# Will this change to a Trainium2 kernel pass its check?

The kernel runs 3 model parts in a row (pe, gru, lumina) on the 8 cores of one Trainium2 chip. It is written with Tile and Bass and kept as a source tree under src/, which a build step joins into one file. The check builds it, runs it in the instruction-level simulator with the race detector on, and compares the outputs with a reference. The source before the change passes.

## The change

~~~diff
--- a/src/lumina/mod.py
+++ b/src/lumina/mod.py
@@ -4,19 +4,20 @@
 from src.lumina import config as c
 AF = mybir.ActivationFunctionType
 ALU = mybir.AluOpType
-def product(nc, a, t, k, s, stream, tk):
-    pe = nc.tensor
-    stream.need(pe, tk["cond"])
-    s.ct.up(pe.transpose(a.bank_bf(2, 12), t["lvrow"][:, :], k.ident[0:12, 0:12]))
-    s.cs.wait(pe, 1)
-    for ch in range(c.K):
-        stream.need(pe, tk["w_mod"][ch // 4])
+def turn_cond(nc, a, t, k, s, stream, tk):
+    stream.need(nc.tensor, tk["cond"])
+    s.ct.up(nc.tensor.transpose(a.bank_bf(6, 12), t["lvrow"][:, :], k.ident[0:12, 0:12]))
+def product(nc, a, t, s, stream, tk, chunks):
+    s.cs.wait(nc.tensor, 1)
+    for ch in chunks:
+        stream.need(nc.tensor, tk["w_mod"][ch // 4])
         for n in range(3):
-            last = pe.matmul(a.bank(7, c.W, rows=slice(32 * n, 32 * n + 1)), lhsT=t["condb"][:, ch : ch + 1], rhs=t["w_mod"][:, ch, c.W * n : c.W * n + c.W], start=ch == 0, stop=ch == c.K - 1)
-    s.md.up(last)
+            last = nc.tensor.matmul(a.bank(7, c.W, rows=slice(32 * n, 32 * n + 1)), lhsT=t["condb"][:, ch : ch + 1], rhs=t["w_mod"][:, ch, c.W * n : c.W * n + c.W], start=ch == 0, stop=ch == c.K - 1)
+    if ch == c.K - 1:
+        s.md.up(last)
 def silu(nc, a, t, s):
     s.ct.wait(nc.scalar, 1)
-    s.cs.up(nc.scalar.activation(t["condb"][:, :], a.bank_bf(2, 12), AF.Silu))
+    s.cs.up(nc.scalar.activation(t["condb"][:, :], a.bank_bf(6, 12), AF.Silu))
 def add_bias(nc, a, t, s, stream, tk):
     s.md.wait(nc.vector, 1)
     for n in range(3):
--- a/src/pe/attention.py
+++ b/src/pe/attention.py
@@ -17,7 +17,6 @@
     if n == 0:
         s.ro.wait(nc.tensor, 12)
         s.nq.wait(nc.tensor, 3)
-        s.fr.wait(nc.tensor, 6)
         s.ht.wait(nc.tensor, 10)
     if n == 1:
         s.t1.wait(nc.tensor, 6)
--- a/src/pe/back.py
+++ b/src/pe/back.py
@@ -4,22 +4,23 @@
 from src.pe import ln_m, load, proj
 def section(tc, a, t, k, ins, stream, tk):
     nc = tc.nc
-    s = Sems(tc, "pb", own="h2 mv fin", pe="vt ct md pj fm tr", act="vec cs", dve="xa st ag fi fo hr", pool="gm bb pp px ve rs xm")
+    s = Sems(tc, "pb", own="h2 mv fin", pe="vt ct md pj fm tr", act="vec cs", dve="xa st ag fi fo hr", pool="gm bb ve rs xm")
     done = {}
     a.used.clear()
     with tc.tile_critical(name="pe_back", done=done):
         ln_m.vectors(nc, a, t, k, s, stream, tk)
-        mod.product(nc, a, t, k, s, stream, tk)
         proj.project(nc, a, t, s, "g")
         proj.project(nc, a, t, s, "e")
+        mod.turn_cond(nc, a, t, k, s, stream, tk)
+        mod.product(nc, a, t, s, stream, tk, range(6))
         ln_m.transpose(nc, a, t, k, s, "g")
         ln_m.fold_mix(nc, a, t, k, s)
+        mod.product(nc, a, t, s, stream, tk, range(6, 12))
         ln_m.transpose(nc, a, t, k, s, "e")
         ln_m.store_vectors(nc, a, t, s)
         mod.silu(nc, a, t, s)
         for own in "ge":
             ln_m.store(nc, a, t, s, nc.scalar, own)
-        mod.add_bias(nc, a, t, s, stream, tk)
         for n in range(2):
             proj.add(nc, a, t, s, "g", n)
             ln_m.stats(nc, t, s, "g", n)
@@ -32,7 +33,7 @@
         ln_m.store(nc, a, t, s, nc.vector, "g")
         ln_m.normalize(nc, t, s, "e")
         ln_m.store(nc, a, t, s, nc.vector, "e")
-        proj.prepare(nc, t, s, stream, tk)
+        mod.add_bias(nc, a, t, s, stream, tk)
         ln_m.prepare(nc, t, s)
         for own in "ge":
             ln_m.rstd(nc, t, k, s, own)
--- a/src/pe/front.py
+++ b/src/pe/front.py
@@ -16,7 +16,7 @@
 def section(tc, a, t, k, ins, stream):
     nc = tc.nc
     s = Sems(tc, "pf", own="ws fin", pe="bm tr ct pj rt nr pv st2 po fl", act="be ht cd cs qb nq vv ex",
-             dve="vec st ag hr t1 qc ro sq nk kb cl fm rc nd", pool="ve rs fr wo")
+             dve="vec st ag hr t1 qc ro sq nk kb cl fm rc nd", pool="ve rs wo pp px")
     done = {}
     a.used.clear()
     with tc.tile_critical(name="pe_front", done=done):
@@ -25,7 +25,6 @@
         tk |= load.second(nc, t, ins, stream, tk)
         for i in range(c.TILES):
             ln_a.rstd(nc, t, k, s, i)
-        qkv.frame(nc, t, s)
         for op, i in steps(PE):
             if op == "T":
                 ln_a.transpose(nc, a, t, k, s, i)
@@ -85,6 +84,7 @@
         tk["w_down"] = load.down(nc, t, ins, stream, 1)
         tk |= l_load.modulation(nc, t, ins, stream)
         proj.fold_scale(nc, t, s, stream, tk)
+        proj.prepare(nc, t, s, stream, tk)
         close(nc, a, s, done, "dve act pe pool")
     return tk
 
--- a/src/pe/ln_m.py
+++ b/src/pe/ln_m.py
@@ -79,7 +79,6 @@
             for f in range(2):
                 scale(nc, t, s, eng, 4 * f + j, t["h2T"][:, 4 * f + j, 96:160], a.bank_bf(3 - j // 2, 64, at=128 * (j % 2) + 64 * f))
 def prepare(nc, t, s):
-    s.px.wait(nc.gpsimd, 2)
     for own in "ge":
         s.bb.up(nc.gpsimd.tensor_tensor(out=t["bb_" + own][:, :], in0=bc(t, own, 2), in1=bc(t, own, 3), op=ALU.mult))
 def residual(nc, t, s):
--- a/src/pe/load.py
+++ b/src/pe/load.py
@@ -22,9 +22,9 @@
 def own_rows(nc, t, ins, pid):
     g = ins["pe_x"][c.FIRST :, :].rearrange("(t s) d -> t s d", t=c.STEPS)
     for s in range(c.STEPS):
-        nc.sync.dma_start(out=t["xo_g"][16 * s : 16 * s + 16, :], in_=g[s, bass.ds(pid * 16, 16), :])
+        nc.scalar.dma_start(out=t["xo_g"][16 * s : 16 * s + 16, :], in_=g[s, bass.ds(pid * 16, 16), :])
     for n in range(2):
-        nc.sync.dma_start(out=t["xo_e"][64 * n : 64 * n + 64, :], in_=ins["pe_x"][bass.ds(pid * 64, 64), 512 * n : 512 * n + 512])
+        nc.scalar.dma_start(out=t["xo_e"][64 * n : 64 * n + 64, :], in_=ins["pe_x"][bass.ds(pid * 64, 64), 512 * n : 512 * n + 512])
 def second(nc, t, ins, stream, tk):
     k = {}
     for ticket in tk["w"] + tk["cs"] + tk["gb"] + tk["bqk"] + [tk["bv"]]:
--- a/src/pe/out.py
+++ b/src/pe/out.py
@@ -6,7 +6,7 @@
     return [(buf[:, :], t["y_g"][:, :], "R (t i) f -> S (t R i) f", {"t": 6})]
 def sends_e(t, buf):
     return [(buf[:, :], t["y_e"][:, :], "R (n m) f -> S (R m) (n f)", {"n": 2})]
-def store(nc, bufs, out):
-    return (nc.sync.dma_start(out=out[c.FIRST :, :], in_=bufs[0][:, :]),
-            nc.sync.dma_start(out=out[0 : c.FIRST, :], in_=bufs[1][:, :]))
+def store(nc, bufs, out, here):
+    return (nc.sync.dma_start(out=out[c.FIRST :, :], in_=bufs[0][:, :], cond=here),
+            nc.sync.dma_start(out=out[0 : c.FIRST, :], in_=bufs[1][:, :], cond=here))
 
--- a/src/pe/plan.py
+++ b/src/pe/plan.py
@@ -35,6 +35,8 @@
     "V": ("D", 14336, (128, 10, 192), BF),
     "bvrow": ("D", 18176, (1, 128), BF),
     "bvraw": ("D", 18432, (1, 128), BF),
+    "tmp_g": ("D", 4096, (96, 1024), F32),
+    "tmp_e": ("D", 25600, (128, 512), F32),
     "sq0": ("D", 25600, (128, 512), BF),
     "sq1": ("D", 26624, (128, 512), BF),
     "rope_tmp": ("D", 32768, (128, 2, 512), BF),
--- a/src/pe/proj.py
+++ b/src/pe/proj.py
@@ -6,7 +6,6 @@
     return t["bc_" + own][0 : OWN[own], j, :]
 def fold_scale(nc, t, s, stream, tk):
     s.ro.wait(nc.gpsimd, 12)
-    s.fr.wait(nc.gpsimd, 6)
     stream.need(nc.gpsimd, tk["bc"][0])
     for ch in range(c.K):
         stream.need(nc.gpsimd, tk["w_o"][ch // 4])
@@ -16,7 +15,7 @@
     for ticket in tk["bc"] + tk["bc_e"]:
         stream.need(pool, ticket)
     for own in "ge":
-        tmp, xb = t["bb_" + own][:, :], t["xb_" + own][:, :]
+        tmp, xb = t["tmp_" + own][:, :], t["xb_" + own][:, :]
         s.pp.up(pool.tensor_tensor(out=tmp, in0=bc(t, own, 0), in1=bc(t, own, 1), op=ALU.mult))
         s.pp.wait(pool, s.pp.count())
         s.px.up(pool.tensor_tensor(out=xb, in0=t["xo_" + own][:, :], in1=tmp, op=ALU.add))
@@ -33,7 +32,6 @@
         s.pj.up(last)
 def add(nc, a, t, s, own, n=0):
     s.pj.wait(nc.vector, n + 1 if own == "g" else 3)
-    s.px.wait(nc.vector, 1 if own == "g" else 2)
     rows, cols = slice(0, OWN[own]), slice(512 * n, 512 * n + 512)
     xb = t["xb_" + own][:, cols]
     s.xa.up(nc.vector.tensor_tensor(out=xb, in0=a.bank(n if own == "g" else 2, rows=rows), in1=xb, op=ALU.add))
--- a/src/pe/qkv.py
+++ b/src/pe/qkv.py
@@ -6,12 +6,11 @@
 def unit(m):
     at, n = c.GROUPS[m // 2]
     return (0 if m % 2 else 1), at, n, ("QA", "QB") if m % 2 else ("KA", "KB")
-def frame(nc, t, s):
-    s.rs.wait(nc.gpsimd, c.TILES)
-    jobs = [(name, slice(half, half + 64), 0.0) for name, half in (("QA", 64), ("QB", 0), ("KA", 64), ("KB", 0))]
-    for name, rows, value in jobs + [("KA", slice(64, 65), 1.0), ("KB", slice(0, 1), 1.0)]:
-        s.fr.wait(nc.gpsimd, s.fr.count())
-        s.fr.up(nc.gpsimd.memset(t[name][rows, :], value))
+def frame(nc, t):
+    for name, half in (("QA", 64), ("QB", 0), ("KA", 64), ("KB", 0)):
+        nc.vector.memset(t[name][half : half + 64, :], 0.0)
+    for name, row in (("KA", 64), ("KB", 0)):
+        nc.vector.memset(t[name][row : row + 1, :], 1.0)
 def duplicate(nc, t, s, stream, tk, j):
     for ticket in tk["cs"][3 * j : 3 * j + 3]:
         stream.need(nc.scalar, ticket)
@@ -88,7 +87,6 @@
         s.nk.up(nc.vector.tensor_reduce(out=t["ksm"][:, m // 2 : m // 2 + 1], in_=a.bank(2 + m % 2, n), axis=mybir.AxisListType.X, op=ALU.max))
     else:
         s.nr.wait(nc.scalar, m + 1)
-        s.fr.wait(nc.scalar, 6)
         for h, name in enumerate(names):
             row = slice(64 - 64 * h, 65 - 64 * h)
             last = nc.scalar.activation(t[name][row, at : at + n], a.bank(2 + m % 2, n, rows=row), AF.Copy, scale=-c.HEAD / 2 * MARGIN)
--- a/src/schedule.py
+++ b/src/schedule.py
@@ -9,7 +9,7 @@
 from src.lumina import out as l_out
 from src.lumina.plan import EARLY as LUMINA_EARLY
 from src.lumina.plan import PLAN as LUMINA_PLAN
-from src.pe import attention_true_max, back, front, load, mlp_section
+from src.pe import attention_true_max, back, front, load, mlp_section, qkv
 from src.pe import out as pe_out
 from src.pe.plan import PLAN as PE_PLAN
 def run(tc, ins, outs):
@@ -21,15 +21,16 @@
     a.place(LUMINA_EARLY)
     a.place(GRU_PLAN)
     a.place(LUMINA_PLAN)
+    load.own_rows(nc, t, ins, nc.scalar.partition_id())
     nc.vector.memset(t["ones"][:, :], 1.0)
     nc.vector.memset(t["V"][:, :, 64:128], 1.0)
     k.early(nc)
+    qkv.frame(nc, t)
     stream = Stream(tc)
     def before_mix():
         tk = front.section(tc, a, t, k, ins, stream)
         tc.no_sync_barrier()
         attention_true_max.again(tc, a, t, k)
-        load.own_rows(nc, t, ins, pid)
         k.late(nc)
         return tk
     tk = exchange.scatter(tc, [(t["recv_g"][:, :, :], t["send_g"][:, :, :]), (t["recv_e"][:, :, :], t["send_e"][:, :, :])], body=before_mix)
@@ -45,7 +46,7 @@
     exchange.scatter(tc, [(t["lrecv"][:, :, :, :], t["lsend"][:, :, :, :])], "R p n S i -> S p n R i")
     sections.project(tc, a, t, k, stream, tk)
     arrived = exchange.gather(tc, t["lh2_all"][:, :, :, :], t["lh2_own"][:, :, :], "R p q i -> S p R q i")
-    for store in (*pe_out.store(nc, y0, outs[0]), nc.sync.dma_start(out=outs[1][:, :], in_=y1[:, :])):
+    for store in (*pe_out.store(nc, y0, outs[0], pid == 0), nc.sync.dma_start(out=outs[1][:, :], in_=y1[:, :], cond=pid == 0)):
         order.behind(tc, store, arrived, "output stores run beside lumina's MLP, not beside its exchanges")
     sections.feed_forward(tc, a, t, k, stream, tk)
     exchange.scatter(tc, [(t["lpr"][:, u, :], t[f"lps{u}"][:, :]) for u in range(2)], "R (S i) f -> S (R i) f")
~~~

## Review

The diff moves memsets, row loads, the pool's preparation and the modulation product. The diff adds tmp_g at D 4096 and tmp_e at D 25600 in src/pe/plan.py. Which tiles share those bytes with tmp_g, tmp_e and the xo and xb tiles?

~~~text
$ cat -n src/pe/plan.py | sed -n '1,65p'
1	from src.common.arena import BF, F32, I32
2	PLAN = {
3	    "x": ("A", 0, (128, 10, 1024), BF),
4	    "hT": ("A", 20480, (128, 8, 1280), BF),
5	    "wraw": ("A", 40960, (128, 3, 8, 128), BF),
6	    "wqkv": ("A", 47104, (128, 3, 8, 128), BF),
7	    "hrow0": ("A", 53248, (128, 1024), BF),
8	    "hrow1": ("A", 55296, (128, 1024), BF),
9	    "hrow2": ("D", 30720, (128, 1024), BF),
10	    "qk0": ("A", 57344, (128, 2, 1280), BF),
11	    "csrow": ("A", 62464, (128, 2, 10, 32), BF),
12	    "w_down": ("A", 0, (128, 32, 1024), BF),
13	    "w_up0": ("B", 0, (128, 8, 2048), BF),
14	    "w_up1": ("B", 32768, (128, 8, 2048), BF),
15	    "w_o": ("C", 0, (128, 8, 1024), BF),
16	    "csdup": ("D", 19456, (128, 2, 10, 128), BF),
17	    "vec": ("D", 3136, (128, 48), F32),
18	    "gain": ("D", 3328, (128, 8), F32),
19	    "bqk": ("D", 3872, (128, 2), BF),
20	    "gb_a": ("D", 3424, (128, 2, 8), BF),
21	    "mv": ("D", 3456, (128, 16, 2), F32),
22	    "rs": ("D", 3584, (128, 16), F32),
23	    "beff": ("D", 3648, (128, 4), F32),
24	    "raw": ("D", 3680, (128, 2, 12), F32),
25	    "ksm": ("D", 3776, (128, 8), F32),
26	    "fm": ("D", 3808, (128, 8), F32),
27	    "flag": ("D", 3840, (1, 1), I32),
28	    "fmx": ("D", 2912, (128, 2, 3), F32),
29	    "cosT": ("D", 4096, (128, 1280), BF),
30	    "sinT": ("D", 6656, (128, 1280), BF),
31	    "QA": ("D", 9216, (128, 1280), BF),
32	    "QB": ("D", 11776, (128, 1280), BF),
33	    "KA": ("D", 28160, (128, 1280), BF),
34	    "KB": ("D", 61440, (128, 1280), BF),
35	    "V": ("D", 14336, (128, 10, 192), BF),
36	    "bvrow": ("D", 18176, (1, 128), BF),
37	    "bvraw": ("D", 18432, (1, 128), BF),
38	    "sq0": ("D", 25600, (128, 512), BF),
39	    "sq1": ("D", 26624, (128, 512), BF),
40	    "rope_tmp": ("D", 32768, (128, 2, 512), BF),
41	    "PT": ("D", 19456, (128, 3, 1024), BF),
42	    "nmx": ("D", 27648, (128, 10, 2), BF),
43	    "rc": ("D", 30720, (128, 2, 256), F32),
44	    "cl": ("D", 32768, (128, 2, 256), F32),
45	    "send_g": ("D", 34816, (128, 8, 96), BF),
46	    "send_e": ("D", 36352, (128, 8, 64), BF),
47	    "recv_g": ("D", 37376, (128, 8, 96), BF),
48	    "recv_e": ("D", 38912, (128, 8, 64), BF),
49	    "xo_g": ("D", 39936, (96, 1024), BF),
50	    "xo_e": ("D", 41984, (128, 512), BF),
51	    "bc_g": ("D", 43008, (128, 4, 1024), BF),
52	    "bc_e": ("D", 51200, (128, 4, 512), BF),
53	    "xb_g": ("D", 55296, (96, 1024), F32),
54	    "xb_e": ("D", 59392, (128, 512), F32),
55	    "h2T": ("D", 61440, (128, 8, 160), BF),
56	    "ones": ("D", 64000, (128, 128), BF),
57	    "vrow": ("D", 64256, (48, 128), BF),
58	    "hid": ("D", 4096, (128, 32, 160), BF),
59	    "bb_g": ("D", 19456, (96, 1024), F32),
60	    "bb_e": ("D", 23552, (128, 512), F32),
61	    "h2_g": ("D", 25600, (96, 1024), BF),
62	    "h2_e": ("D", 27648, (128, 512), BF),
63	    "y_g": ("D", 28672, (96, 1024), BF),
64	    "y_e": ("D", 30720, (128, 512), BF),
65	}
~~~

By the diff's places, tmp_g at D 4096 to 8192 lies over cosT and sinT of the listing, and tmp_e at D 25600 over sq0 and sq1. Which steps of the front section precede fold_scale?

~~~text
$ cat -n src/pe/front.py | sed -n '1,80p'
1	from src.common.sems import Sems, close
2	from src.common.warm import warm
3	from src.lumina import load as l_load
4	from src.pe import attention, ln_a, load, proj, qkv
5	from src.pe import config as c
6	PE = """H12 T0 H3 T1 H2 B K0 T2 Q0 V0 T3 V1 x0 y0 T4 c0 c1 c2 T5 K1 c3 c4 c5 Q1 T6 k0 q0 T7 k1 V2 x1 T8 q1 y1 V3 T9
7	        K2 V4 k2 Q2 x2 q2 y2"""
8	ACT = "T0 W T1 B K0 T2 Q0 D0 V0 T3 V1 D1 T4 c0 c1 c2 y0 T5 K1 c3 c4 c5 Q1 T6 T7 V2 T8 y1 V3 T9 K2 V4 Q2 y2"
9	DVE = """S0 G0 S1 N0 G1 S2 N1 A W G2 S3 N2 G3 S4 N3 G4 x0 y0 S5 N4 G5 X0 S6 N5 G6 S7 N6 G7 S8 N7 G8 S9 N8 G9 x1 y1
10	         k0 q0 N9 X1 k1 q1 x2 k2 X2 Z y2 q2"""
11	UNIT = {"K": lambda g: 2 * g, "Q": lambda g: 2 * g + 1}
12	NORM = {"x": "K", "y": "Q"}
13	def steps(order):
14	    for step in order.split():
15	        yield step[0], int(step[1:] or 0)
16	def section(tc, a, t, k, ins, stream):
17	    nc = tc.nc
18	    s = Sems(tc, "pf", own="ws fin", pe="bm tr ct pj rt nr pv st2 po fl", act="be ht cd cs qb nq vv ex",
19	             dve="vec st ag hr t1 qc ro sq nk kb cl fm rc nd", pool="ve rs fr wo")
20	    done = {}
21	    a.used.clear()
22	    with tc.tile_critical(name="pe_front", done=done):
23	        tk = load.first(nc, t, ins, stream)
24	        nc.scalar.preload_act_table_set("natural_log_exp_and_others")
25	        tk |= load.second(nc, t, ins, stream, tk)
26	        for i in range(c.TILES):
27	            ln_a.rstd(nc, t, k, s, i)
28	        qkv.frame(nc, t, s)
29	        for op, i in steps(PE):
30	            if op == "T":
31	                ln_a.transpose(nc, a, t, k, s, i)
32	            elif op == "B":
33	                ln_a.biases(nc, a, t, s, stream, tk)
34	            elif op == "H":
35	                warm(nc, a, t, i, 7)
36	            elif op in "xy":
37	                qkv.norms(nc, a, t, k, s, UNIT[NORM[op]](i))
38	            elif op == "c":
39	                qkv.table_block(nc, a, t, k, s, i)
40	            elif op == "V":
41	                qkv.values(nc, a, t, s, i)
42	            elif op in "KQ":
43	                qkv.project(nc, a, t, s, UNIT[op](i))
44	            else:
45	                qkv.rotate(nc, a, t, k, s, UNIT[op.upper()](i))
46	        for op, i in steps(ACT):
47	            if op == "D":
48	                qkv.duplicate(nc, t, s, stream, tk, i)
49	            elif op == "W":
50	                ln_a.scale_weights(nc, t, s, stream, tk, nc.scalar, range(3))
51	            elif op == "T":
52	                ln_a.evacuate(nc, a, t, s, i)
53	            elif op == "B":
54	                ln_a.store_biases(nc, a, t, s, stream, tk)
55	            elif op == "c":
56	                qkv.store_block(nc, a, t, s, i)
57	            elif op == "V":
58	                qkv.store_values(nc, a, t, s, i)
59	            elif op == "y":
60	                qkv.store_norms(nc, a, t, s, 2 * i + 1)
61	            else:
62	                qkv.add_bias(nc, a, t, s, UNIT[op](i))
63	        for op, i in steps(DVE):
64	            if op == "S":
65	                ln_a.stats(nc, t, s, stream, tk, i)
66	            elif op == "G":
67	                ln_a.aggregate(nc, t, s, i)
68	            elif op == "N":
69	                ln_a.normalize(nc, t, s, i)
70	            elif op in "xy":
71	                qkv.square(nc, t, s, UNIT[NORM[op]](i))
72	            elif op == "X":
73	                qkv.store_norms(nc, a, t, s, 2 * i)
74	            elif op == "Z":
75	                qkv.key_bound(nc, t, s)
76	            elif op == "A":
77	                ln_a.gain(nc, t, s, stream, tk)
78	            elif op == "W":
79	                ln_a.scale_weights(nc, t, s, stream, tk, nc.vector, range(3, 8))
80	            else:
~~~

The early hazards are those shared bytes. What does the end of the front section do before and after fold_scale?

~~~text
$ cat -n src/pe/front.py | sed -n '80,89p'
80	            else:
81	                qkv.combine(nc, a, t, s, UNIT[op.upper()](i))
82	        attention.programs(nc, a, t, k, s)
83	        s.vv.wait(nc.sync, 5)
84	        s.ro.wait(nc.sync, 12)
85	        tk["w_down"] = load.down(nc, t, ins, stream, 1)
86	        tk |= l_load.modulation(nc, t, ins, stream)
87	        proj.fold_scale(nc, t, s, stream, tk)
88	        close(nc, a, s, done, "dve act pe pool")
89	    return tk
~~~

Those lines put fold_scale last before close, after the attention programs, with a wait on ro at 12 and vv at 5 for sync loads. The preparation moves to the front. What does prepare wait for and write, and who read its results before the change?

~~~text
$ cat -n src/pe/proj.py | sed -n '1,39p'
1	from concourse import mybir
2	from src.pe import config as c
3	ALU = mybir.AluOpType
4	OWN = {"g": 96, "e": 128}
5	def bc(t, own, j):
6	    return t["bc_" + own][0 : OWN[own], j, :]
7	def fold_scale(nc, t, s, stream, tk):
8	    s.ro.wait(nc.gpsimd, 12)
9	    s.fr.wait(nc.gpsimd, 6)
10	    stream.need(nc.gpsimd, tk["bc"][0])
11	    for ch in range(c.K):
12	        stream.need(nc.gpsimd, tk["w_o"][ch // 4])
13	        s.wo.up(nc.gpsimd.tensor_tensor(out=t["w_o"][:, ch, :], in0=t["w_o"][:, ch, :], in1=t["bc_g"][:, 0, :], op=ALU.mult))
14	def prepare(nc, t, s, stream, tk):
15	    pool = nc.gpsimd
16	    for ticket in tk["bc"] + tk["bc_e"]:
17	        stream.need(pool, ticket)
18	    for own in "ge":
19	        tmp, xb = t["bb_" + own][:, :], t["xb_" + own][:, :]
20	        s.pp.up(pool.tensor_tensor(out=tmp, in0=bc(t, own, 0), in1=bc(t, own, 1), op=ALU.mult))
21	        s.pp.wait(pool, s.pp.count())
22	        s.px.up(pool.tensor_tensor(out=xb, in0=t["xo_" + own][:, :], in1=tmp, op=ALU.add))
23	def project(nc, a, t, s, own):
24	    if own == "g":
25	        for n in range(2):
26	            for ch in range(8):
27	                last = nc.tensor.matmul(a.bank(n, rows=slice(0, 96)), lhsT=t["recv_g"][:, ch, :], rhs=t["w_o"][:, ch, 512 * n : 512 * n + 512], start=ch == 0, stop=ch == 7)
28	            s.pj.up(last)
29	    else:
30	        for ch in range(8):
31	            for n in range(2):
32	                last = nc.tensor.matmul(a.bank(2, rows=slice(64 * n, 64 * n + 64)), lhsT=t["recv_e"][:, ch, :], rhs=t["w_o"][:, ch, 512 * n : 512 * n + 512], start=ch == 0, stop=ch == 7)
33	        s.pj.up(last)
34	def add(nc, a, t, s, own, n=0):
35	    s.pj.wait(nc.vector, n + 1 if own == "g" else 3)
36	    s.px.wait(nc.vector, 1 if own == "g" else 2)
37	    rows, cols = slice(0, OWN[own]), slice(512 * n, 512 * n + 512)
38	    xb = t["xb_" + own][:, cols]
39	    s.xa.up(nc.vector.tensor_tensor(out=xb, in0=a.bank(n if own == "g" else 2, rows=rows), in1=xb, op=ALU.add))
~~~

The preparation waits for the stream tickets, writes tmp from the bc tiles, waits for its own pp and writes xb from the xo tiles and tmp; px was waited for in proj.add. Its safety over cosT, sinT and sq0 hangs on fold_scale's ro wait at 12. Where do qkv's rotate, combine, square and norms read and write those tiles and increment ro?

~~~text
$ cat -n src/pe/qkv.py | sed -n '1,80p'
1	from concourse import mybir
2	from src.common import rope
3	from src.pe import config as c
4	AF = mybir.ActivationFunctionType
5	ALU = mybir.AluOpType
6	def unit(m):
7	    at, n = c.GROUPS[m // 2]
8	    return (0 if m % 2 else 1), at, n, ("QA", "QB") if m % 2 else ("KA", "KB")
9	def frame(nc, t, s):
10	    s.rs.wait(nc.gpsimd, c.TILES)
11	    jobs = [(name, slice(half, half + 64), 0.0) for name, half in (("QA", 64), ("QB", 0), ("KA", 64), ("KB", 0))]
12	    for name, rows, value in jobs + [("KA", slice(64, 65), 1.0), ("KB", slice(0, 1), 1.0)]:
13	        s.fr.wait(nc.gpsimd, s.fr.count())
14	        s.fr.up(nc.gpsimd.memset(t[name][rows, :], value))
15	def duplicate(nc, t, s, stream, tk, j):
16	    for ticket in tk["cs"][3 * j : 3 * j + 3]:
17	        stream.need(nc.scalar, ticket)
18	    for h in range(2):
19	        s.cd.up(rope.duplicate(nc, t["csrow"], t["csdup"], c.TILES, j, h))
20	def block(x):
21	    return x // 3, *((0, 4, 0), (512, 4, 4), (1024, 2, 8))[x % 3]
22	def table_block(nc, a, t, k, s, x):
23	    j, at, w, tile = block(x)
24	    s.cd.wait(nc.tensor, 2 * j + 2)
25	    s.cs.wait(nc.tensor, x - 1)
26	    for n in range(w):
27	        last = rope.transpose(nc, t["csdup"], j, tile + n, w, n, k.ident, a.bank(4 + x % 2, 128 * w))
28	    s.ct.up(last)
29	def store_block(nc, a, t, s, x):
30	    j, at, w, _ = block(x)
31	    s.ct.wait(nc.scalar, x + 1)
32	    s.cs.up(nc.scalar.copy(t[("cosT", "sinT")[j]][:, at : at + 128 * w], a.bank(4 + x % 2, 128 * w)))
33	def project(nc, a, t, s, m):
34	    col, at, n, _ = unit(m)
35	    s.ws.wait(nc.tensor, 8)
36	    s.ht.wait(nc.tensor, (at + n) // 128)
37	    s.nk.wait(nc.tensor, (m - 2) // 2 + 1 if m > 1 and m % 2 == 0 else 0)
38	    s.nq.wait(nc.tensor, (m - 2) // 2 + 1 if m > 1 and m % 2 else 0)
39	    ps = a.bank(2 + m % 2, n)
40	    for ch in range(c.K):
41	        last = nc.tensor.matmul(ps, lhsT=t["wqkv"][:, col, ch, :], rhs=t["hT"][:, ch, at : at + n], start=ch == 0, stop=ch == c.K - 1)
42	    s.pj.up(last)
43	def add_bias(nc, a, t, s, m):
44	    col, at, n, _ = unit(m)
45	    s.be.wait(nc.scalar, 2)
46	    s.pj.wait(nc.scalar, m + 1)
47	    s.qb.up(nc.scalar.activation(t["qk0"][:, col, at : at + n], a.bank(2 + m % 2, n), AF.Identity, bias=t["beff"][:, col : col + 1]))
48	def rotate(nc, a, t, k, s, m):
49	    col, at, n, _ = unit(m)
50	    s.qb.wait(nc.tensor, m + 1)
51	    s.cs.wait(nc.tensor, 6)
52	    s.t1.wait(nc.tensor, m - 1)
53	    s.rt.up(nc.tensor.matmul(a.bank(4 + m % 2, n), lhsT=k.rot, rhs=t["qk0"][:, col, at : at + n], start=True, stop=True))
54	def combine(nc, a, t, s, m):
55	    col, at, n, names = unit(m)
56	    cols = slice(at, at + n)
57	    q, tmp = t["qk0"][:, col, cols], t["rope_tmp"][:, m % 2, 0:n]
58	    s.cs.wait(nc.vector, 6)
59	    s.rt.wait(nc.vector, m + 1)
60	    s.t1.up(nc.vector.tensor_tensor(out=tmp, in0=a.bank(4 + m % 2, n), in1=t["sinT"][:, cols], op=ALU.mult))
61	    s.qc.up(nc.vector.tensor_tensor(out=q, in0=q, in1=t["cosT"][:, cols], op=ALU.mult))
62	    s.qc.wait(nc.vector, m + 1)
63	    for h, name in enumerate(names):
64	        rows = slice(64 * h, 64 * h + 64)
65	        s.ro.up(nc.vector.tensor_tensor(out=t[name][rows, cols], in0=q[rows], in1=tmp[rows], op=ALU.add))
66	MARGIN = 1 + 1 / 64
67	def square(nc, t, s, m):
68	    col, at, n, _ = unit(m)
69	    q = t["qk0"][:, col, at : at + n]
70	    s.qb.wait(nc.vector, m + 1)
71	    s.nr.wait(nc.vector, m - 1)
72	    s.sq.up(nc.vector.tensor_tensor(out=t[f"sq{m % 2}"][:, 0:n], in0=q, in1=q, op=ALU.mult))
73	def norms(nc, a, t, k, s, m):
74	    col, _, n, _ = unit(m)
75	    s.sq.wait(nc.tensor, m + 1)
76	    rhs = t[f"sq{m % 2}"][:, 0:n]
77	    if col:
78	        last = nc.tensor.matmul(a.bank(2 + m % 2, n), lhsT=k.head_mean, rhs=rhs, start=True, stop=True)
79	    else:
80	        for h in range(2):
~~~

The lines showed ro incremented by combine on nc.vector, while norms for m=5 reads sq1 on nc.tensor as the last PE step y2, after rotate q2; ro at 12 therefore does not itself follow that read. What do the rest of norms, store_norms and store_values wait for?

~~~text
$ cat -n src/pe/qkv.py | sed -n '77,121p'
77	    if col:
78	        last = nc.tensor.matmul(a.bank(2 + m % 2, n), lhsT=k.head_mean, rhs=rhs, start=True, stop=True)
79	    else:
80	        for h in range(2):
81	            row = slice(64 - 64 * h, 65 - 64 * h)
82	            last = nc.tensor.matmul(a.bank(2 + m % 2, n, rows=row), lhsT=k.head_mean[:, 64 * h : 64 * h + 1], rhs=rhs, start=True, stop=True)
83	    s.nr.up(last)
84	def store_norms(nc, a, t, s, m):
85	    col, at, n, names = unit(m)
86	    if col:
87	        s.nr.wait(nc.vector, m + 1)
88	        s.nk.up(nc.vector.tensor_reduce(out=t["ksm"][:, m // 2 : m // 2 + 1], in_=a.bank(2 + m % 2, n), axis=mybir.AxisListType.X, op=ALU.max))
89	    else:
90	        s.nr.wait(nc.scalar, m + 1)
91	        s.fr.wait(nc.scalar, 6)
92	        for h, name in enumerate(names):
93	            row = slice(64 - 64 * h, 65 - 64 * h)
94	            last = nc.scalar.activation(t[name][row, at : at + n], a.bank(2 + m % 2, n, rows=row), AF.Copy, scale=-c.HEAD / 2 * MARGIN)
95	        s.nq.up(last)
96	def key_bound(nc, t, s):
97	    v, x = nc.vector, t["ksm"]
98	    s.nk.wait(v, 3)
99	    s.kb.up(v.tensor_reduce(out=x[:, 4:5], in_=x[:, 0:3], axis=mybir.AxisListType.X, op=ALU.max))
100	    s.kb.wait(v, 1)
101	    for h in range(2):
102	        s.kb.up(v.tensor_copy(x[64 * h : 64 * h + 64, 5:6], x[64 - 64 * h : 128 - 64 * h, 4:5]))
103	    s.kb.wait(v, 3)
104	    s.kb.up(v.tensor_tensor(out=x[:, 6:7], in0=x[:, 4:5], in1=x[:, 5:6], op=ALU.max))
105	    s.kb.wait(v, 4)
106	    s.kb.up(v.tensor_scalar(x[:, 7:8], x[:, 6:7], -c.SCALE * c.HEAD / 2 * MARGIN, None, ALU.mult))
107	def values(nc, a, t, s, v):
108	    s.ws.wait(nc.tensor, 8)
109	    s.ht.wait(nc.tensor, 2 * v + 2)
110	    s.be.wait(nc.tensor, 3)
111	    s.vv.wait(nc.tensor, v - 1)
112	    for i in range(2):
113	        ps = a.bank(6 + v % 2, 128, at=128 * i)
114	        for ch in range(c.K):
115	            nc.tensor.matmul(ps, lhsT=t["hT"][:, ch, 128 * (2 * v + i) : 128 * (2 * v + i) + 128], rhs=t["wqkv"][:, 2, ch, :], start=ch == 0, stop=False)
116	        last = nc.tensor.matmul(ps, lhsT=t["ones"][0:1, :], rhs=t["bvrow"][:, :], start=False, stop=True)
117	    s.pv.up(last)
118	def store_values(nc, a, t, s, v):
119	    s.pv.wait(nc.scalar, v + 1)
120	    out = t["V"][:, 2 * v : 2 * v + 2, :].rearrange("p n (x d) -> p n x d", x=3)[:, :, 0::2, :]
121	    s.vv.up(nc.scalar.copy(out, a.bank(6 + v % 2, 256).rearrange("p (n x d) -> p n x d", n=2, x=2)))
~~~

The rest of qkv.py showed norms incrementing nr on nc.tensor and store_norms for y2 waiting on nr on nc.scalar; nothing there ties the pool to nr. The pool could also be held back by stream tickets whose loads are issued behind waits. Where do the bc, bc_e, w_o and xo loads stand, on which queues, and behind which waits?

~~~text
$ cat -n src/pe/load.py | sed -n '1,46p'
1	from concourse import bass
2	from src.common import rope
3	from src.pe import config as c
4	VECS = (("pe_g_m", 0, 8), ("pe_b_m", 8, 8), ("pe_b_up", 16, 32))
5	BC = ("pe_ls_a", "pe_b_o", "pe_ls_m", "pe_b_down")
6	def first(nc, t, ins, stream):
7	    k = {"w": [], "cs": []}
8	    sp, pool = nc.sync, nc.gpsimd
9	    x = ins["pe_x"].rearrange("(n p) d -> p n d", p=128)
10	    weights = {0: (1, "pe_w_k"), 1: (0, "pe_w_q"), 2: (2, "pe_w_v")}
11	    for i in range(c.TILES):
12	        k["x", i] = stream.load(sp, t["x"][:, i, :], x[:, i, :])
13	        if i in weights:
14	            m, name = weights[i]
15	            k["w"].append(stream.load(sp, t["wraw"][:, m, :, :], ins[name].rearrange("(p j) n -> p j n", j=8)))
16	        if i in (3, 4):
17	            k["cs"] += rope.load(stream, sp, ins[("pe_cos", "pe_sin")[i - 3]], t["csrow"], i - 3, ((0, 4), (512, 4), (1024, 2)))
18	    k["gb"] = [stream.load(pool, t["gb_a"][:, j, :], ins[name].rearrange("(p j) -> p j", j=8)) for j, name in enumerate(("pe_g_a", "pe_b_a"))]
19	    k["bqk"] = [stream.load(pool, t["bqk"][:, j : j + 1], ins[name].rearrange("(p o) -> p o", o=1)) for j, name in enumerate(("pe_b_q", "pe_b_k"))]
20	    k["bv"] = stream.load(pool, t["bvraw"][:, :], ins["pe_b_v"][:].partition_broadcast(1))
21	    return k
22	def own_rows(nc, t, ins, pid):
23	    g = ins["pe_x"][c.FIRST :, :].rearrange("(t s) d -> t s d", t=c.STEPS)
24	    for s in range(c.STEPS):
25	        nc.sync.dma_start(out=t["xo_g"][16 * s : 16 * s + 16, :], in_=g[s, bass.ds(pid * 16, 16), :])
26	    for n in range(2):
27	        nc.sync.dma_start(out=t["xo_e"][64 * n : 64 * n + 64, :], in_=ins["pe_x"][bass.ds(pid * 64, 64), 512 * n : 512 * n + 512])
28	def second(nc, t, ins, stream, tk):
29	    k = {}
30	    for ticket in tk["w"] + tk["cs"] + tk["gb"] + tk["bqk"] + [tk["bv"]]:
31	        stream.need(nc.sync, ticket)
32	    k["vec"] = [stream.load(nc.sync, t["vrow"][row : row + n, :], ins[name].rearrange("(c p) -> c p", p=128)) for name, row, n in VECS]
33	    k["bc"] = [stream.load(nc.sync, t["bc_g"][:, j, :], ins[name][:].partition_broadcast(128)) for j, name in enumerate(BC)]
34	    k["bc_e"] = []
35	    for n in range(2):
36	        for ticket in k["bc"]:
37	            stream.need(nc.sync, ticket)
38	        k["bc_e"].append(stream.load(nc.sync, t["bc_e"][64 * n : 64 * n + 64, :, :], t["bc_g"][64 * n : 64 * n + 64, :, 512 * n : 512 * n + 512]))
39	    w_o, w_up = (ins[n].rearrange("(c p) n -> p c n", p=128) for n in ("pe_w_o", "pe_w_up"))
40	    k["w_o"] = [stream.load(nc.sync, t["w_o"][:, 4 * m : 4 * m + 4, :], w_o[:, 4 * m : 4 * m + 4, :]) for m in range(2)]
41	    for half in range(2):
42	        k["w_up", half] = [stream.load(nc.sync, t[f"w_up{half}"][:, 2 * m : 2 * m + 2, :], w_up[:, 2 * m : 2 * m + 2, 2048 * half : 2048 * half + 2048]) for m in range(4)]
43	    return k
44	def down(nc, t, ins, stream, part):
45	    w = ins["pe_w_down"].rearrange("(c p) n -> p c n", p=128)
46	    return [stream.load(nc.sync, t["w_down"][:, 4 * m : 4 * m + 4, :], w[:, 4 * m : 4 * m + 4, :]) for m in range(4 * part, 4 * part + 4)]
~~~

In load.py the bc and w_o loads go on nc.sync without a wait on nr. So sq1 is open against tmp_e unless pool work before fold_scale waits. Which lines of src/ name nc.gpsimd or pool?

~~~text
$ grep -rnE 'gpsimd|pool' src
src/pe/proj.py:8:    s.ro.wait(nc.gpsimd, 12)
src/pe/proj.py:9:    s.fr.wait(nc.gpsimd, 6)
src/pe/proj.py:10:    stream.need(nc.gpsimd, tk["bc"][0])
src/pe/proj.py:12:        stream.need(nc.gpsimd, tk["w_o"][ch // 4])
src/pe/proj.py:13:        s.wo.up(nc.gpsimd.tensor_tensor(out=t["w_o"][:, ch, :], in0=t["w_o"][:, ch, :], in1=t["bc_g"][:, 0, :], op=ALU.mult))
src/pe/proj.py:15:    pool = nc.gpsimd
src/pe/proj.py:17:        stream.need(pool, ticket)
src/pe/proj.py:20:        s.pp.up(pool.tensor_tensor(out=tmp, in0=bc(t, own, 0), in1=bc(t, own, 1), op=ALU.mult))
src/pe/proj.py:21:        s.pp.wait(pool, s.pp.count())
src/pe/proj.py:22:        s.px.up(pool.tensor_tensor(out=xb, in0=t["xo_" + own][:, :], in1=tmp, op=ALU.add))
src/pe/front.py:19:             dve="vec st ag hr t1 qc ro sq nk kb cl fm rc nd", pool="ve rs fr wo")
src/pe/front.py:88:        close(nc, a, s, done, "dve act pe pool")
src/pe/ln_m.py:40:        s.ag.wait(nc.gpsimd, 1)
src/pe/ln_m.py:42:        s.fo.wait(nc.gpsimd, 2)
src/pe/ln_m.py:82:    s.px.wait(nc.gpsimd, 2)
src/pe/ln_m.py:84:        s.bb.up(nc.gpsimd.tensor_tensor(out=t["bb_" + own][:, :], in0=bc(t, own, 2), in1=bc(t, own, 3), op=ALU.mult))
src/pe/ln_m.py:87:        s.hr.wait(nc.gpsimd, 1 if own == "g" else 2)
src/pe/ln_m.py:88:        s.bb.wait(nc.gpsimd, 2)
src/pe/ln_m.py:89:        s.xm.up(nc.gpsimd.tensor_tensor(out=t["xb_" + own][:, :], in0=t["xb_" + own][:, :], in1=t["bb_" + own][:, :], op=ALU.add))
src/pe/ln_a.py:48:    s.ag.wait(nc.gpsimd, i + 1)
src/pe/back.py:7:    s = Sems(tc, "pb", own="h2 mv fin", pe="vt ct md pj fm tr", act="vec cs", dve="xa st ag fi fo hr", pool="gm bb pp px ve rs xm")
src/pe/back.py:39:        s.pj.wait(nc.gpsimd, 3)
src/pe/back.py:40:        s.gm.up(nc.gpsimd.memset(t["gh0"][:, :], 0.0))
src/pe/back.py:48:        close(nc, a, s, done, "dve act pe pool", [(s.mv, ["modv"]), (s.h2, ["h2T", 0, 3])])
src/pe/load.py:8:    sp, pool = nc.sync, nc.gpsimd
src/pe/load.py:18:    k["gb"] = [stream.load(pool, t["gb_a"][:, j, :], ins[name].rearrange("(p j) -> p j", j=8)) for j, name in enumerate(("pe_g_a", "pe_b_a"))]
src/pe/load.py:19:    k["bqk"] = [stream.load(pool, t["bqk"][:, j : j + 1], ins[name].rearrange("(p o) -> p o", o=1)) for j, name in enumerate(("pe_b_q", "pe_b_k"))]
src/pe/load.py:20:    k["bv"] = stream.load(pool, t["bvraw"][:, :], ins["pe_b_v"][:].partition_broadcast(1))
src/pe/qkv.py:10:    s.rs.wait(nc.gpsimd, c.TILES)
src/pe/qkv.py:13:        s.fr.wait(nc.gpsimd, s.fr.count())
src/pe/qkv.py:14:        s.fr.up(nc.gpsimd.memset(t[name][rows, :], value))
src/gru/recur.py:75:    s.hm.wait(nc.gpsimd, n + 1)
src/gru/recur.py:76:    s.hl.wait(nc.gpsimd, 2 * n + 2)
src/gru/recur.py:79:    s.kp.up(nc.gpsimd.tensor_copy(out, src))
src/gru/section.py:11:             pool="kp rs rv rp")
src/gru/section.py:80:        close(nc, a, s, done, "dve act pe pool", [(s.ho, ["hn_own"])], [every])
src/gru/out.py:25:    pool = nc.gpsimd
src/gru/out.py:27:        stream.need(pool, ticket)
src/gru/out.py:28:    s.kp.wait(pool, s.kp.count())
src/gru/out.py:29:    s.rs.up(pool.tensor_tensor(out=t["gyp"][:, :], in0=t["y_g"][0:64, 0:768], in1=t["gb_o"][:, :], op=ALU.add))
(52 lines in all)
~~~

The pool list of 52 lines was cut at 40. The tmp_e write against the sq1 read stays open on the lines read. The back section now transposes the condition into bank 6 and splits the bank 7 product around ln_m's transposes for g and fold_mix. Which banks do ln_m's vectors, transpose, fold_mix and stores use, and who waits for whom?

~~~text
$ cat -n src/pe/ln_m.py | sed -n '1,80p'
1	from concourse import mybir
2	from src.common import norm
3	from src.pe import config as c
4	from src.pe.proj import OWN, bc
5	AF = mybir.ActivationFunctionType
6	ALU = mybir.AluOpType
7	SLOT = {"g": 10, "e": 11}
8	def vectors(nc, a, t, k, s, stream, tk):
9	    for ticket in tk["vec"]:
10	        stream.need(nc.tensor, ticket)
11	    s.vt.up(nc.tensor.transpose(a.bank_bf(3, 48, at=64), t["vrow"][:, :], k.ident[0:48, 0:48]))
12	def store_vectors(nc, a, t, s):
13	    s.vt.wait(nc.scalar, 1)
14	    s.vec.up(nc.scalar.copy(t["vec"][:, :], a.bank_bf(3, 48, at=64)))
15	def mv(t, own):
16	    return t["mv"][0 : OWN[own], SLOT[own], :]
17	def rs(t, own):
18	    return t["rs"][0 : OWN[own], SLOT[own] : SLOT[own] + 1]
19	def stats(nc, t, s, own, n=0):
20	    s.xa.wait(nc.vector, n + 1 if own == "g" else 3)
21	    raw = t["raw"][0 : OWN[own], SLOT[own] - 10, 6 * n : 6 * n + 6]
22	    s.st.up(nc.vector.bn_stats(out=raw, in_=t["xb_" + own][:, 512 * n : 512 * n + 512]))
23	def aggregate(nc, t, s, own):
24	    parts = 2 if own == "g" else 1
25	    s.st.wait(nc.vector, 2 if own == "g" else 3)
26	    s.ag.up(nc.vector.bn_aggr(out=mv(t, own), in_=t["raw"][0 : OWN[own], SLOT[own] - 10, 0 : 6 * parts]))
27	    if own == "e":
28	        s.ag.wait(nc.vector, 2)
29	        s.fi.up(norm.fold_in(nc, mv(t, "e")))
30	def fold_mix(nc, a, t, k, s):
31	    s.fi.wait(nc.tensor, 1)
32	    s.fm.up(norm.fold_mix(nc, a.bank(3, 2), k.mix2, mv(t, "e")))
33	def fold_out(nc, a, t, s):
34	    s.fm.wait(nc.vector, 1)
35	    s.fo.up(nc.vector.tensor_copy(mv(t, "e"), a.bank(3, 2)))
36	    s.fo.wait(nc.vector, 1)
37	    s.fo.up(norm.fold_out(nc, mv(t, "e")))
38	def rstd(nc, t, k, s, own):
39	    if own == "g":
40	        s.ag.wait(nc.gpsimd, 1)
41	    else:
42	        s.fo.wait(nc.gpsimd, 2)
43	    s.rs.up(norm.rstd(nc, mv(t, own)[:, 1:2], rs(t, own), k.mhalf[0 : OWN[own], 0:1], c.EPS, s.ve, 1.0 if own == "g" else -1.0))
44	def normalize(nc, t, s, own):
45	    s.rs.wait(nc.vector, 1 if own == "g" else 2)
46	    s.hr.up(norm.normalize(nc, t["h2_" + own][:, :], t["xb_" + own][:, :], mv(t, own)[:, 0:1], rs(t, own)))
47	def transpose(nc, a, t, k, s, own):
48	    h = t["h2_" + own]
49	    if own == "g":
50	        s.hr.wait(nc.tensor, 1)
51	        for ch in range(c.K):
52	            ps = a.bank_bf(4 + ch // 5, 96, at=128 * (ch % 5))
53	            last = nc.tensor.transpose(ps, h[:, 128 * ch : 128 * ch + 128], k.ident[0:96, 0:96])
54	            if ch in (4, 7):
55	                s.tr.up(last)
56	    else:
57	        s.hr.wait(nc.tensor, 2)
58	        s.fo.wait(nc.tensor, 1)
59	        for j in range(4):
60	            last = nc.tensor.transpose(a.bank_bf(3 - j // 2, 128, at=128 * (j % 2)), h[:, 128 * j : 128 * j + 128], k.ident)
61	            if j % 2:
62	                s.tr.up(last)
63	def scale(nc, t, s, eng, ch, out, ps):
64	    g, b = t["vec"][:, ch : ch + 1], t["vec"][:, 8 + ch : 9 + ch]
65	    if eng is nc.scalar:
66	        s.h2.up(eng.activation(out, ps, AF.Identity, bias=b, scale=g))
67	    else:
68	        s.h2.up(eng.tensor_scalar(out, ps, g, b, ALU.mult, ALU.add))
69	def store(nc, a, t, s, eng, own):
70	    on_act = eng is nc.scalar
71	    s.vec.wait(eng, 1)
72	    if own == "g":
73	        s.tr.wait(eng, 2 if on_act else 1)
74	        for ch in range(5, 8) if on_act else range(5):
75	            scale(nc, t, s, eng, ch, t["h2T"][:, ch, 0:96], a.bank_bf(4 + ch // 5, 96, at=128 * (ch % 5)))
76	    else:
77	        s.tr.wait(eng, 4 if on_act else 3)
78	        for j in range(2, 4) if on_act else range(2):
79	            for f in range(2):
80	                scale(nc, t, s, eng, 4 * f + j, t["h2T"][:, 4 * f + j, 96:160], a.bank_bf(3 - j // 2, 64, at=128 * (j % 2) + 64 * f))
~~~

The order of engines in the back section decides whether the moved add_bias or the second half of the product can close a cycle of waits. What is the full program order of src/pe/back.py before the change?

~~~text
$ cat -n src/pe/back.py | sed -n '1,48p'
1	from src.common.sems import Sems, close
2	from src.lumina import load as l_load
3	from src.lumina import mod
4	from src.pe import ln_m, load, proj
5	def section(tc, a, t, k, ins, stream, tk):
6	    nc = tc.nc
7	    s = Sems(tc, "pb", own="h2 mv fin", pe="vt ct md pj fm tr", act="vec cs", dve="xa st ag fi fo hr", pool="gm bb pp px ve rs xm")
8	    done = {}
9	    a.used.clear()
10	    with tc.tile_critical(name="pe_back", done=done):
11	        ln_m.vectors(nc, a, t, k, s, stream, tk)
12	        mod.product(nc, a, t, k, s, stream, tk)
13	        proj.project(nc, a, t, s, "g")
14	        proj.project(nc, a, t, s, "e")
15	        ln_m.transpose(nc, a, t, k, s, "g")
16	        ln_m.fold_mix(nc, a, t, k, s)
17	        ln_m.transpose(nc, a, t, k, s, "e")
18	        ln_m.store_vectors(nc, a, t, s)
19	        mod.silu(nc, a, t, s)
20	        for own in "ge":
21	            ln_m.store(nc, a, t, s, nc.scalar, own)
22	        mod.add_bias(nc, a, t, s, stream, tk)
23	        for n in range(2):
24	            proj.add(nc, a, t, s, "g", n)
25	            ln_m.stats(nc, t, s, "g", n)
26	        ln_m.aggregate(nc, t, s, "g")
27	        proj.add(nc, a, t, s, "e")
28	        ln_m.stats(nc, t, s, "e")
29	        ln_m.aggregate(nc, t, s, "e")
30	        ln_m.normalize(nc, t, s, "g")
31	        ln_m.fold_out(nc, a, t, s)
32	        ln_m.store(nc, a, t, s, nc.vector, "g")
33	        ln_m.normalize(nc, t, s, "e")
34	        ln_m.store(nc, a, t, s, nc.vector, "e")
35	        proj.prepare(nc, t, s, stream, tk)
36	        ln_m.prepare(nc, t, s)
37	        for own in "ge":
38	            ln_m.rstd(nc, t, k, s, own)
39	        s.pj.wait(nc.gpsimd, 3)
40	        s.gm.up(nc.gpsimd.memset(t["gh0"][:, :], 0.0))
41	        ln_m.residual(nc, t, s)
42	        s.md.wait(nc.sync, 1)
43	        tk["w_down"] = load.down(nc, t, ins, stream, 0) + tk["w_down"]
44	        s.pj.wait(nc.sync, 3)
45	        tk |= l_load.projections(nc, t, ins, stream)
46	        s.gm.wait(nc.sync, 1)
47	        s.bb.wait(nc.sync, 2)
48	        close(nc, a, s, done, "dve act pe pool", [(s.mv, ["modv"]), (s.h2, ["h2T", 0, 3])])
~~~

No cycle was found in back.py's waits. Does ln_a.rstd or a later line in src/pe/ln_a.py make nc.gpsimd wait for nr or anything past the sq1 read?

~~~text
$ cat -n src/pe/ln_a.py | sed -n '1,65p'
1	from concourse import mybir
2	from src.common import norm
3	from src.pe import config as c
4	AF = mybir.ActivationFunctionType
5	ALU = mybir.AluOpType
6	def gain(nc, t, s, stream, tk):
7	    stream.need(nc.vector, tk["gb"][0])
8	    s.vec.up(nc.vector.tensor_copy(t["gain"][:, :], t["gb_a"][:, 0, :]))
9	def biases(nc, a, t, s, stream, tk):
10	    pe = nc.tensor
11	    for ticket in [tk["gb"][1]] + tk["w"] + [tk["bv"]]:
12	        stream.need(pe, ticket)
13	    s.ht.wait(pe, 2)
14	    b_a = t["gb_a"][:, 1, :]
15	    for m in range(2):
16	        for ch in range(c.K):
17	            pe.matmul(a.bank(1, 1, at=m), lhsT=t["wraw"][:, m, ch, :], rhs=b_a[:, ch : ch + 1], start=ch == 0, stop=ch == c.K - 1)
18	    row = a.bank(1, 128, rows=slice(0, 1), at=64)
19	    for ch in range(c.K):
20	        pe.matmul(row, lhsT=b_a[:, ch : ch + 1], rhs=t["wraw"][:, 2, ch, :], start=ch == 0, stop=False)
21	    s.bm.up(pe.matmul(row, lhsT=t["ones"][0:1, 0:1], rhs=t["bvraw"][:, :], start=False, stop=True))
22	def store_biases(nc, a, t, s, stream, tk):
23	    for ticket in tk["bqk"]:
24	        stream.need(nc.scalar, ticket)
25	    s.bm.wait(nc.scalar, 1)
26	    for m in range(2):
27	        s.be.up(nc.scalar.activation(t["beff"][:, m : m + 1], a.bank(1, 1, at=m), AF.Identity, bias=t["bqk"][:, m : m + 1]))
28	    s.be.up(nc.scalar.copy(t["bvrow"][:, :], a.bank(1, 128, rows=slice(0, 1), at=64)))
29	def scale_weights(nc, t, s, stream, tk, eng, chunks):
30	    s.vec.wait(eng, 1)
31	    for ticket in tk["w"]:
32	        stream.need(eng, ticket)
33	    for ch in chunks:
34	        out, w, g = t["wqkv"][:, :, ch, :], t["wraw"][:, :, ch, :], t["gain"][:, ch : ch + 1]
35	        if eng is nc.scalar:
36	            s.ws.up(eng.activation(out, w, AF.Copy, scale=g))
37	        else:
38	            s.ws.up(eng.tensor_scalar(out, w, g, None, ALU.mult))
39	def stats(nc, t, s, stream, tk, i):
40	    stream.need(nc.vector, tk["x", i])
41	    raw = t["raw"][:, i % 2, :]
42	    for j in range(2):
43	        s.st.up(nc.vector.bn_stats(out=raw[:, 6 * j : 6 * j + 6], in_=t["x"][:, i, 512 * j : 512 * j + 512]))
44	def aggregate(nc, t, s, i):
45	    s.st.wait(nc.vector, 2 * i + 2)
46	    s.ag.up(nc.vector.bn_aggr(out=t["mv"][:, i, :], in_=t["raw"][:, i % 2, :]))
47	def rstd(nc, t, k, s, i):
48	    s.ag.wait(nc.gpsimd, i + 1)
49	    s.rs.up(norm.rstd(nc, t["mv"][:, i, 1:2], t["rs"][:, i : i + 1], k.mhalf[:, 0:1], c.EPS, s.ve))
50	def normalize(nc, t, s, i):
51	    s.rs.wait(nc.vector, i + 1)
52	    s.tr.wait(nc.vector, i - 2)
53	    s.hr.up(norm.normalize(nc, t[f"hrow{i % 3}"][:, :], t["x"][:, i, :], t["mv"][:, i, 0:1], t["rs"][:, i : i + 1]))
54	def transpose(nc, a, t, k, s, i):
55	    s.hr.wait(nc.tensor, i + 1)
56	    s.ht.wait(nc.tensor, i - 1)
57	    s.be.wait(nc.tensor, 3 if i == 3 else 0)
58	    ps, h = a.bank_bf(i % 2), t[f"hrow{i % 3}"]
59	    for ch in range(c.K):
60	        last = nc.tensor.transpose(ps[:, 128 * ch : 128 * ch + 128], h[:, ch :: c.K], k.ident)
61	    s.tr.up(last)
62	def evacuate(nc, a, t, s, i):
63	    s.tr.wait(nc.scalar, i + 1)
64	    ps = a.bank_bf(i % 2).rearrange("p (c r) -> p c r", c=c.K)
65	    s.ht.up(nc.scalar.copy(t["hT"][:, :, 128 * i : 128 * i + 128], ps))
~~~

No line of ln_a.py makes nc.gpsimd wait for nr. The width of sq1 for m=5 depends on c.GROUPS. What are GROUPS, and so the bytes of the last sq1 read against tmp_e?

~~~text
$ cat -n src/pe/config.py | sed -n '1,9p'
1	ROWS, D, HEADS, HEAD, HIDDEN = 1280, 1024, 16, 64, 4096
2	TILES = ROWS // 128
3	K = D // 128
4	EPS = 1e-5
5	SCALE = 0.125
6	FIRST = 512
7	G, E = 96, 64
8	STEPS, SEQ = 6, 16
9	GROUPS = ((0, 256), (256, 512), (768, 512))
~~~

GROUPS gives 512 columns for m=5. Open: the GRU plan and the cond rules. Does the check report tmp_e against sq1?

## Verdict

1. The change moves proj.prepare from the back section to the end of the front, behind fold_scale on nc.gpsimd, and puts its scratch into tmp_g (D 4096 to 8192) and tmp_e (D 25600 to 27648).
2. Before, the scratch was bb_g and bb_e, written after the front had closed, so no front reader could meet it.
3. tmp_g lies over cosT and sinT. combine on nc.vector reads both before incrementing ro, and fold_scale waits for ro at 12: closed.
4. tmp_e lies over sq0 and sq1 (26624 to 27648). norms on nc.tensor reads sq1 for m=5, 512 columns, at PE step y2, the last one, after q2. The latest PE step that ro at 12 needs is rotate q2 (rt), issued before y2. nr at 6 is waited for on nc.scalar, not by the pool. The bc, bc_e and w_o tickets come from sync loads ahead of its vv and ro waits; ln_a.rstd waits for ag and does not wait for nr. The write is therefore unordered with the read, however late it comes.
5. fr: the memsets now run on nc.vector ahead of the critical section; likely ordered by Tile.
6. Back: cs 1 precedes fold_mix, and banks 6 and 7 are clear of banks 0 to 5 there; no cycle was found. The px wait is likely replaced by the close of the front.
7. Open: GRU tiles, the cond stores and the scalar row loads; weighed as lesser. The risk in step 4 weighs most and likely fires as a data race.

Forecast: data race.

## The check

~~~text
tile_stack_pe_gru_lumina.py: 46 modules, 2039 lines
E   concourse.bass_interp.WorkerRaceCondition: Worker process crashed during simulation: 1 (exit code 1), 2 (exit code 1), 3 (exit code 1), 4 (exit code 1), 5 (exit code 1), 6 (exit code 1), 7 (exit code 1), 8 (exit code 1)
E   Worker 1 raised bass_rust.RaceCondition: Single-core race (core 0)
E   WRITE(timed_kernel/tmp_e_144) without proper synchronization with prior op READ(timed_kernel/sq1_146) which is PE instruction #295, but this WRITE is only synchronized with PE instructions through #293.
E   Prior Instruction I-765 :  PE Matmult out=[dt.float32@banks23_set+512:[[1024, 1], [1, 512]]] in=[dt.bfloat16@timed_kernel/sq1_146_set:[[512, 128], [1, 512]], dt.bfloat16@timed_kernel/cst_96_set+320:[[640, 128], [1, 1]]] start_tensor_calc=True stop_tensor_calc=True tile_size=(128, 32) tile_position=(0, 0)  update:S[pe_5]++1 layer=timed_kernel
E   Current Instruction I-1409 :  PL TensorTensor out=[dt.float32@timed_kernel/tmp_e_144_set:[[512, 128], [1, 512]]] in=[dt.bfloat16@timed_kernel/bc_e_159_set:[[2048, 128], [1, 512]], dt.bfloat16@timed_kernel/bc_e_159_set+512:[[2048, 128], [1, 512]]] op=AluOpType.mult  update:S[pool_3]++1 layer=timed_kernel
E   Prior READ AP: PhysicalAccessPattern(ap=[[512, 128], [1, 512]], offset=0, dtype=dt.bfloat16, dynamic_ap_info=None, memref='timed_kernel/sq1_146', memsetref='timed_kernel/sq1_146_set', shape_register=None, bass_ap=None)
E   Current WRITE AP: PhysicalAccessPattern(ap=[[512, 128], [1, 512]], offset=0, dtype=dt.float32, dynamic_ap_info=None, memref='timed_kernel/tmp_e_144', memsetref='timed_kernel/tmp_e_144_set', shape_register=None, bass_ap=None)
E   Shadow view of prior READ:404
E   Shadow view of current WRITE:631
E   Prior Instruction Traceback:
E     File "test_sim_stack_pe_gru_lumina.py", line 1161, in test_tile_stack_pe_gru_lumina
E       _rtest()
E     File "test_sim_stack_pe_gru_lumina.py", line 867, in test_tile_stack_pe_gru_lumina
E       _ret = tile_stack_pe_gru_lumina_kernel(tc, ins, outs)
E     File "src/main.py:8, in tile_stack_pe_gru_lumina_kernel
E       schedule__run(tc, ins, outs)
E     File "src/schedule.py:36, in schedule__run
E       tk = common_exchange__scatter(tc, [(t["recv_g"][:, :, :], t["send_g"][:, :, :]), (t["recv_e"][:, :, :], t["send_e"][:, :, :])], body=before_mix)
E     File "src/common/exchange.py:6, in common_exchange__scatter
E       made = body()
E     File "src/schedule.py:31, in before_mix
E       tk = pe_front__section(tc, a, t, k, ins, stream)
E     File "src/pe/front.py:36, in pe_front__section
E       pe_qkv__norms(nc, a, t, k, s, pe_front__UNIT[pe_front__NORM[op]](i))
E     File "src/pe/qkv.py:81, in pe_qkv__norms
E       last = nc.tensor.matmul(a.bank(2 + m % 2, n, rows=row), lhsT=k.head_mean[:, 64 * h : 64 * h + 1], rhs=rhs, start=True, stop=True)
E   Current Instruction Traceback:
E     File "test_sim_stack_pe_gru_lumina.py", line 1161, in test_tile_stack_pe_gru_lumina
E       _rtest()
E     File "test_sim_stack_pe_gru_lumina.py", line 867, in test_tile_stack_pe_gru_lumina
E       _ret = tile_stack_pe_gru_lumina_kernel(tc, ins, outs)
E     File "src/main.py:8, in tile_stack_pe_gru_lumina_kernel
E       schedule__run(tc, ins, outs)
E     File "src/schedule.py:36, in schedule__run
E       tk = common_exchange__scatter(tc, [(t["recv_g"][:, :, :], t["send_g"][:, :, :]), (t["recv_e"][:, :, :], t["send_e"][:, :, :])], body=before_mix)
E     File "src/common/exchange.py:6, in common_exchange__scatter
E       made = body()
E     File "src/schedule.py:31, in before_mix
E       tk = pe_front__section(tc, a, t, k, ins, stream)
E     File "src/pe/front.py:87, in pe_front__section
...
E     File "src/pe/proj.py:19, in pe_proj__prepare
E       s.pp.up(pool.tensor_tensor(out=tmp, in0=pe_proj__bc(t, own, 0), in1=pe_proj__bc(t, own, 1), op=pe_proj__ALU.mult))
E   caused by RuntimeError: in instruction I-1409: OpDebugInfo(OpDebugInfoData { op_name: None, tensorizer_id: None, filename: Some("tile_stack_pe_gru_lumina.py"), lineno: Some(745), bass_funcname: Some("pe_proj__prepare"), kernel_name: Some("test_tile_stack_pe_gru_lumina:timed_kernel"), 
E   (The other workers' errors are in this exception's `raised`, and on stderr.)
1 failed
~~~

## Finding the cause

The check did report tmp_e against sq1: proj.py line 19 on the pool is synchronized with PE instructions through #293, while the read is #295 from norms at qkv.py line 81. The cure is likely a wait on nr ahead of the tmp_e write. How do the first lines of the changed src/pe/proj.py stand?

~~~text
$ cat -n src/pe/proj.py | sed -n '6,38p'
6	    return t["bc_" + own][0 : OWN[own], j, :]
7	def fold_scale(nc, t, s, stream, tk):
8	    s.ro.wait(nc.gpsimd, 12)
9	    stream.need(nc.gpsimd, tk["bc"][0])
10	    for ch in range(c.K):
11	        stream.need(nc.gpsimd, tk["w_o"][ch // 4])
12	        s.wo.up(nc.gpsimd.tensor_tensor(out=t["w_o"][:, ch, :], in0=t["w_o"][:, ch, :], in1=t["bc_g"][:, 0, :], op=ALU.mult))
13	def prepare(nc, t, s, stream, tk):
14	    pool = nc.gpsimd
15	    for ticket in tk["bc"] + tk["bc_e"]:
16	        stream.need(pool, ticket)
17	    for own in "ge":
18	        tmp, xb = t["tmp_" + own][:, :], t["xb_" + own][:, :]
19	        s.pp.up(pool.tensor_tensor(out=tmp, in0=bc(t, own, 0), in1=bc(t, own, 1), op=ALU.mult))
20	        s.pp.wait(pool, s.pp.count())
21	        s.px.up(pool.tensor_tensor(out=xb, in0=t["xo_" + own][:, :], in1=tmp, op=ALU.add))
22	def project(nc, a, t, s, own):
23	    if own == "g":
24	        for n in range(2):
25	            for ch in range(8):
26	                last = nc.tensor.matmul(a.bank(n, rows=slice(0, 96)), lhsT=t["recv_g"][:, ch, :], rhs=t["w_o"][:, ch, 512 * n : 512 * n + 512], start=ch == 0, stop=ch == 7)
27	            s.pj.up(last)
28	    else:
29	        for ch in range(8):
30	            for n in range(2):
31	                last = nc.tensor.matmul(a.bank(2, rows=slice(64 * n, 64 * n + 64)), lhsT=t["recv_e"][:, ch, :], rhs=t["w_o"][:, ch, 512 * n : 512 * n + 512], start=ch == 0, stop=ch == 7)
32	        s.pj.up(last)
33	def add(nc, a, t, s, own, n=0):
34	    s.pj.wait(nc.vector, n + 1 if own == "g" else 3)
35	    rows, cols = slice(0, OWN[own]), slice(512 * n, 512 * n + 512)
36	    xb = t["xb_" + own][:, cols]
37	    s.xa.up(nc.vector.tensor_tensor(out=xb, in0=a.bank(n if own == "g" else 2, rows=rows), in1=xb, op=ALU.add))
~~~

The changed proj.py has prepare with the stream tickets as its first waits and tmp_e written at line 19, as the check's traceback says; nothing there waits on nr. norms increments nr once for each of m=0 to 5. Does a pool wait for nr at 6 ahead of the tmp writes clear the report?

The race detector names the pool's write of tmp_e (src/pe/proj.py line 19) against the PE read of sq1 (src/pe/qkv.py line 81). The change put tmp_e in src/pe/plan.py at D 25600, a 2048-byte row of 512 F32 that ends at 27648 and so covers sq0 and sq1 (26624 to 27648), and moved prepare into the front. fold_scale's wait for ro at 12 follows combine on nc.vector, which needs rotate q2 on nc.tensor; the read by norms for y2 (m=5) is issued after q2. So the pool is ordered with PE through instruction #293, but not with #295. The end of that read is marked by nr at 6, one increment for each m from 0 to 5, and the pool never waited for it.

~~~diff
--- a/src/pe/proj.py
+++ b/src/pe/proj.py
@@ -12,6 +12,7 @@
         s.wo.up(nc.gpsimd.tensor_tensor(out=t["w_o"][:, ch, :], in0=t["w_o"][:, ch, :], in1=t["bc_g"][:, 0, :], op=ALU.mult))
 def prepare(nc, t, s, stream, tk):
     pool = nc.gpsimd
+    s.nr.wait(pool, 6)
     for ticket in tk["bc"] + tk["bc_e"]:
         stream.need(pool, ticket)
     for own in "ge":
~~~

The race on tmp_e and sq1 should go away, since nr at 6 follows both matmuls of y2, and no PE step up to y2 waits for prepare, so no cycle arises. The check likely passes; the GRU tiles, the cond stores and the scalar row loads were not worked through and could still fail.

~~~text
tile_stack_pe_gru_lumina.py: 46 modules, 2040 lines
E   concourse.bass_interp.WorkerRaceCondition: Worker process crashed during simulation: 1 (exit code 1), 2 (exit code 1), 3 (exit code 1), 4 (exit code 1), 5 (exit code 1), 6 (exit code 1), 7 (exit code 1), 8 (exit code 1)
E   Worker 1 raised bass_rust.PsumBankConflict: PSUM bank conflict (core 0): PE WRITE(banks67) and the earlier DVE READ(banks67) both use PSUM bank 7, partitions 0-31, and nothing orders them: the earlier instruction is DVE instruction #169 and engine PE is only synchronized with DVE instructions through #168. Two engines may not access one 2048-byte PSUM bank within the same 32-partition quadrant at the same time, reads included and whether or not their bytes overlap (here partitions 0-0 on DVE and 0-127 on PE): the bank is one single-ported RAM per partition and the hardware does not arbitrate. On trn2 the NEFF runs to completion and NRT reports TRAINIUM_NC_ERROR_TYPE_PSUM_COLLISION (NRT_EXEC_COMPLETED_WITH_ERR, code 1004), a colliding read can return corrupted data and a colliding Activation or DVE write is mostly dropped; measured for every pairing of a PE write, an Activation read or write and a DVE read or write in one block, clean across quadrants and across banks. Order the two with a semaphore wait, or put them on different banks. (neuron-cc's scheduler fences such pairs, in
E   Prior Instruction I-2016 : DVE TensorTensor wait:S[load_SP_7]>=64 out=[dt.float32@timed_kernel/modv_173_set:[[384, 1], [1, 384]]] in=[dt.float32@banks67_set+512:[[1024, 1], [1, 384]], dt.bfloat16@timed_kernel/bmod_174_set:[[384, 1], [1, 384]]] op=AluOpType.add  update:S[pb_mv]++1 layer=timed_kernel
E   Current Instruction I-2142 :  PE Matmult out=[dt.float32@banks67_set+512:[[1024, 128], [1, 160]]] in=[dt.bfloat16@timed_kernel/h2T_162_set:[[1280, 128], [1, 160]], dt.bfloat16@timed_kernel/w_up0_118_set+128:[[16384, 128], [1, 128]]] start_tensor_calc=True stop_tensor_calc=False tile_size=(128, 128) tile_position=(0, 0)  layer=timed_kernel
E   Prior READ AP: PhysicalAccessPattern(ap=[[1024, 1], [1, 384]], offset=512, dtype=dt.float32, dynamic_ap_info=None, memref='banks67', memsetref='banks67_set', shape_register=None, bass_ap=None)
E   Current WRITE AP: PhysicalAccessPattern(ap=[[1024, 128], [1, 160]], offset=512, dtype=dt.float32, dynamic_ap_info=None, memref='banks67', memsetref='banks67_set', shape_register=None, bass_ap=None)
E   Prior Instruction Traceback:
E     File "test_sim_stack_pe_gru_lumina.py", line 1161, in test_tile_stack_pe_gru_lumina
E       _rtest()
E     File "test_sim_stack_pe_gru_lumina.py", line 867, in test_tile_stack_pe_gru_lumina
E       _ret = tile_stack_pe_gru_lumina_kernel(tc, ins, outs)
E     File "src/main.py:8, in tile_stack_pe_gru_lumina_kernel
E       schedule__run(tc, ins, outs)
E     File "src/schedule.py:37, in schedule__run
E       pe_back__section(tc, a, t, k, ins, stream, tk)
E     File "src/pe/back.py:36, in pe_back__section
E       lumina_mod__add_bias(nc, a, t, s, stream, tk)
E     File "src/lumina/mod.py:26, in lumina_mod__add_bias
E       s.mv.up(nc.vector.tensor_tensor(out=t["modv"][row, :], in0=a.bank(7, lumina_config__W, rows=row), in1=t["bmod"][row, :], op=lumina_mod__ALU.add))
E   Current Instruction Traceback:
E     File "test_sim_stack_pe_gru_lumina.py", line 1161, in test_tile_stack_pe_gru_lumina
E       _rtest()
E     File "test_sim_stack_pe_gru_lumina.py", line 867, in test_tile_stack_pe_gru_lumina
E       _ret = tile_stack_pe_gru_lumina_kernel(tc, ins, outs)
E     File "src/main.py:8, in tile_stack_pe_gru_lumina_kernel
E       schedule__run(tc, ins, outs)
E     File "src/schedule.py:39, in schedule__run
E       pe_mlp_section__section(tc, a, t, k, ins, stream, tk, every)
E     File "src/pe/mlp_section.py:23, in pe_mlp_section__section
E       pe_mlp__up(nc, a, t, s, stream, tk, m)
E     File "src/pe/mlp.py:19, in pe_mlp__up
E       last = pe.matmul(ps, lhsT=t[f"w_up{half}"][:, ch, at : at + 128], rhs=t["h2T"][:, ch, :], start=ch == 0, stop=ch == pe_config__K - 1)
E   (The other workers' errors are in this exception's `raised`, and on stderr.)
1 failed
~~~

The sq1 report is gone; now bank 7, read by DVE add_bias in the back section (mod.py line 26), conflicts with the PE write in src/pe/mlp.py line 19, one DVE instruction short. Which banks does the MLP section's up use and which waits stand ahead of its first bank 7 write?

~~~text
$ cat -n src/pe/mlp.py | sed -n '1,42p'
1	from concourse import mybir
2	from src.pe import config as c
3	from src.pe.proj import OWN, bc
4	AF = mybir.ActivationFunctionType
5	ALU = mybir.AluOpType
6	M = c.HIDDEN // 128
7	UP_BANKS = (6, 7, 0, 1)
8	LATE = 16
9	ORDER = tuple(range(LATE, M)) + tuple(range(LATE))
10	def up(nc, a, t, s, stream, tk, m):
11	    pe = nc.tensor
12	    half, at = m // 16, 128 * (m % 16)
13	    if m % 16 == 0:
14	        for ticket in tk["w_up", half]:
15	            stream.need(pe, ticket)
16	    s.ge.wait(pe, m - 3)
17	    ps = a.bank(UP_BANKS[m % 4], 160)
18	    for ch in range(c.K):
19	        last = pe.matmul(ps, lhsT=t[f"w_up{half}"][:, ch, at : at + 128], rhs=t["h2T"][:, ch, :], start=ch == 0, stop=ch == c.K - 1)
20	    s.up.up(last)
21	def gelu(nc, a, t, s, m):
22	    s.up.wait(nc.scalar, m + 1)
23	    s.ge.up(nc.scalar.activation(t["hid"][:, m, :], a.bank(UP_BANKS[m % 4], 160), AF.Gelu_apprx_tanh, bias=t["vec"][:, 16 + m : 17 + m]))
24	def down_g(nc, a, t, s, stream, tk, n):
25	    for i, m in enumerate(ORDER):
26	        s.ge.wait(nc.tensor, m + 1)
27	        stream.need(nc.tensor, tk["w_down"][m // 4])
28	        last = nc.tensor.matmul(a.bank(2 + n, rows=slice(0, 96)), lhsT=t["hid"][:, m, 0:96], rhs=t["w_down"][:, m, 512 * n : 512 * n + 512], start=i == 0, stop=i == M - 1)
29	    s.dn.up(last)
30	def down_e(nc, a, t, i):
31	    m = ORDER[i]
32	    for n in range(2):
33	        last = nc.tensor.matmul(a.bank(6, rows=slice(64 * n, 64 * n + 64)), lhsT=t["hid"][:, m, 96:160], rhs=t["w_down"][:, m, 512 * n : 512 * n + 512], start=i == 0, stop=i == M - 1)
34	    return last
35	def finish(nc, a, t, s, own, n=0):
36	    rows, cols = slice(0, OWN[own]), slice(512 * n, 512 * n + 512)
37	    if own == "g":
38	        s.dn.wait(nc.vector, n + 1)
39	    tmp = t["bb_" + own][:, cols]
40	    s.fy.up(nc.vector.tensor_tensor(out=tmp, in0=a.bank(2 + n if own == "g" else 6, rows=rows), in1=bc(t, own, 2)[:, cols], op=ALU.mult))
41	    s.fy.wait(nc.vector, s.fy.count())
42	    s.y.up(nc.vector.tensor_tensor(out=t["y_" + own][:, cols], in0=t["xb_" + own][:, cols], in1=tmp, op=ALU.add))
~~~

What does src/pe/mlp_section.py do before up, and does it order nc.tensor behind mv?

~~~text
$ cat -n src/pe/mlp_section.py | sed -n '1,43p'
1	from src.common.sems import Sems, close
2	from src.gru import drive
3	from src.gru import load as gru_load
4	from src.lumina import fold, mod, tables
5	from src.lumina import load as l_load
6	from src.pe import mlp
7	def section(tc, a, t, k, ins, stream, tk, every):
8	    nc = tc.nc
9	    s = Sems(tc, "pm", own="ge y fin", pe="mt gt bt lt up dn", act="ld", dve="mc bs lf lw lc fy se")
10	    done = {}
11	    a.used.clear()
12	    with tc.tile_critical(name="pe_mlp", done=done):
13	        tk |= gru_load.small(nc, t, ins, stream)
14	        row = stream.load(nc.sync, t["modrow"][:, :], every.rearrange("r o (c p) -> (r o c) p", p=128))
15	        s.up.wait(nc.sync, mlp.M // 2)
16	        tk |= gru_load.w_in(nc, t, ins, stream)
17	        s.up.wait(nc.sync, mlp.M)
18	        tk |= gru_load.weights(nc, t, ins, stream)
19	        s.lw.wait(nc.sync, 1)
20	        s.bt.wait(nc.sync, 1)
21	        tk |= l_load.mlp_down(nc, t, ins, stream)
22	        for m in range(mlp.M):
23	            mlp.up(nc, a, t, s, stream, tk, m)
24	            if m == 16:
25	                tables.transpose(nc, a, t, k, s)
26	                fold.head_vectors(nc, a, t, k, s, stream, tk)
27	                mod.columns(nc, a, t, k, s, stream, row)
28	            if m == 20:
29	                fold.biases(nc, a, t, s, stream, tk)
30	        for n in range(2):
31	            mlp.down_g(nc, a, t, s, stream, tk, n)
32	        for m in range(mlp.M):
33	            mlp.gelu(nc, a, t, s, m)
34	            if m == 8:
35	                tables.duplicate(nc, t, s, stream, tk)
36	        tables.store(nc, a, t, s)
37	        mod.store_columns(nc, a, t, s)
38	        fold.store(nc, a, t, s)
39	        fold.projections(nc, t, s, stream, tk)
40	        drive.selectors(nc, t, k, s)
41	        for n in range(2):
42	            mlp.finish(nc, a, t, s, "g", n)
43	        close(nc, a, s, done, "dve act pe", [(s.ge, ["hid", 0, 3]), (s.y, ["y_g"])], [every])
~~~

The early entry for mv names modv alone, and the change splits the product and moves add_bias. How do the lines of the changed src/lumina/mod.py count mv and what does gather read?

~~~text
$ cat -n src/lumina/mod.py | sed -n '1,39p'
1	from concourse import mybir
2	from src.common import exchange
3	from src.common.arena import F32
4	from src.lumina import config as c
5	AF = mybir.ActivationFunctionType
6	ALU = mybir.AluOpType
7	def turn_cond(nc, a, t, k, s, stream, tk):
8	    stream.need(nc.tensor, tk["cond"])
9	    s.ct.up(nc.tensor.transpose(a.bank_bf(6, 12), t["lvrow"][:, :], k.ident[0:12, 0:12]))
10	def product(nc, a, t, s, stream, tk, chunks):
11	    s.cs.wait(nc.tensor, 1)
12	    for ch in chunks:
13	        stream.need(nc.tensor, tk["w_mod"][ch // 4])
14	        for n in range(3):
15	            last = nc.tensor.matmul(a.bank(7, c.W, rows=slice(32 * n, 32 * n + 1)), lhsT=t["condb"][:, ch : ch + 1], rhs=t["w_mod"][:, ch, c.W * n : c.W * n + c.W], start=ch == 0, stop=ch == c.K - 1)
16	    if ch == c.K - 1:
17	        s.md.up(last)
18	def silu(nc, a, t, s):
19	    s.ct.wait(nc.scalar, 1)
20	    s.cs.up(nc.scalar.activation(t["condb"][:, :], a.bank_bf(6, 12), AF.Silu))
21	def add_bias(nc, a, t, s, stream, tk):
22	    s.md.wait(nc.vector, 1)
23	    for n in range(3):
24	        row = slice(32 * n, 32 * n + 1)
25	        stream.need(nc.vector, tk["b_mod"][n])
26	        s.mv.up(nc.vector.tensor_tensor(out=t["modv"][row, :], in0=a.bank(7, c.W, rows=row), in1=t["bmod"][row, :], op=ALU.add))
27	def gather(tc, t):
28	    every = tc.nc.dram_tensor("mod_all", [8, 3, c.W], F32)
29	    exchange.gather(tc, every[:, :, :], t["modv"][0:65:32, :], "R p f -> S R p f")
30	    return every[:, :, :]
31	def columns(nc, a, t, k, s, stream, ticket):
32	    stream.need(nc.tensor, ticket)
33	    s.mt.up(nc.tensor.transpose(a.bank(5, 72), t["modrow"][:, :], k.ident32[0:72, 0:72]))
34	def store_columns(nc, a, t, s):
35	    s.mt.wait(nc.vector, 1)
36	    ps = a.bank(5, 72)
37	    nc.vector.tensor_copy(t["modT"][:, :], ps)
38	    nc.vector.tensor_copy(t["modb"][:, :], ps)
39	    s.mc.up(nc.vector.tensor_scalar(t["scaleT"][:, :], ps, 1.0, None, ALU.add))
~~~

The close of the back section lists the early semaphores with their tiles and banks. How does the changed src/pe/back.py end, and where does add_bias stand among the nc.vector work?

~~~text
$ cat -n src/pe/back.py | sed -n '5,49p'
5	def section(tc, a, t, k, ins, stream, tk):
6	    nc = tc.nc
7	    s = Sems(tc, "pb", own="h2 mv fin", pe="vt ct md pj fm tr", act="vec cs", dve="xa st ag fi fo hr", pool="gm bb ve rs xm")
8	    done = {}
9	    a.used.clear()
10	    with tc.tile_critical(name="pe_back", done=done):
11	        ln_m.vectors(nc, a, t, k, s, stream, tk)
12	        proj.project(nc, a, t, s, "g")
13	        proj.project(nc, a, t, s, "e")
14	        mod.turn_cond(nc, a, t, k, s, stream, tk)
15	        mod.product(nc, a, t, s, stream, tk, range(6))
16	        ln_m.transpose(nc, a, t, k, s, "g")
17	        ln_m.fold_mix(nc, a, t, k, s)
18	        mod.product(nc, a, t, s, stream, tk, range(6, 12))
19	        ln_m.transpose(nc, a, t, k, s, "e")
20	        ln_m.store_vectors(nc, a, t, s)
21	        mod.silu(nc, a, t, s)
22	        for own in "ge":
23	            ln_m.store(nc, a, t, s, nc.scalar, own)
24	        for n in range(2):
25	            proj.add(nc, a, t, s, "g", n)
26	            ln_m.stats(nc, t, s, "g", n)
27	        ln_m.aggregate(nc, t, s, "g")
28	        proj.add(nc, a, t, s, "e")
29	        ln_m.stats(nc, t, s, "e")
30	        ln_m.aggregate(nc, t, s, "e")
31	        ln_m.normalize(nc, t, s, "g")
32	        ln_m.fold_out(nc, a, t, s)
33	        ln_m.store(nc, a, t, s, nc.vector, "g")
34	        ln_m.normalize(nc, t, s, "e")
35	        ln_m.store(nc, a, t, s, nc.vector, "e")
36	        mod.add_bias(nc, a, t, s, stream, tk)
37	        ln_m.prepare(nc, t, s)
38	        for own in "ge":
39	            ln_m.rstd(nc, t, k, s, own)
40	        s.pj.wait(nc.gpsimd, 3)
41	        s.gm.up(nc.gpsimd.memset(t["gh0"][:, :], 0.0))
42	        ln_m.residual(nc, t, s)
43	        s.md.wait(nc.sync, 1)
44	        tk["w_down"] = load.down(nc, t, ins, stream, 0) + tk["w_down"]
45	        s.pj.wait(nc.sync, 3)
46	        tk |= l_load.projections(nc, t, ins, stream)
47	        s.gm.wait(nc.sync, 1)
48	        s.bb.wait(nc.sync, 2)
49	        close(nc, a, s, done, "dve act pe pool", [(s.mv, ["modv"]), (s.h2, ["h2T", 0, 3])])
~~~

up writes bank 6 first and bank 7 second with no mv wait; add_bias is now the last nc.vector work listed before close, whose early list frees banks67 (pair 3) on h2 and only modv on mv. All pair 3 accesses seen in back precede mv at 3. Does freeing pair 3 on mv instead of h2 clear the conflict?

The message names DVE's read of bank 7 in add_bias (src/lumina/mod.py line 26) against the PE write of bank 7 in mlp.up (src/pe/mlp.py line 19, UP_BANKS 6, 7, 0, 1). src/pe/back.py line 49 closes early with pair 3, banks 6 and 7, on s.h2. That held while add_bias stood ahead of the nc.vector stores that increment h2. The change moved add_bias behind both stores (line 36), so h2 can reach its count before the three reads of bank 7. The MLP's first write of bank 7 then waits for nothing that follows them. mv at 3 marks their end. It also follows the other uses of pair 3: silu's read of bank 6 increments cs, product waits for cs, md follows product, and add_bias waits for md.

~~~diff
--- a/src/pe/back.py
+++ b/src/pe/back.py
@@ -46,5 +46,5 @@
         tk |= l_load.projections(nc, t, ins, stream)
         s.gm.wait(nc.sync, 1)
         s.bb.wait(nc.sync, 2)
-        close(nc, a, s, done, "dve act pe pool", [(s.mv, ["modv"]), (s.h2, ["h2T", 0, 3])])
+        close(nc, a, s, done, "dve act pe pool", [(s.mv, ["modv", 3]), (s.h2, ["h2T", 0])])
 
~~~

The bank 7 conflict should go away, since the MLP's writes of pair 3 wait for mv at 3, and h2T and banks 0 and 1 still wait for h2. add_bias waits for no MLP instruction, so no cycle arises. The check likely passes, unless the output stores with cond, which run later, fail.

~~~text
tile_stack_pe_gru_lumina.py: 46 modules, 2040 lines
Relative error of output 0 in the simulator: 3.132e-03
Relative error of output 1 in the simulator: 4.552e-03
Relative error of output 2 in the simulator: 4.995e-03
1 passed
~~~

The fix was run again with one part left out at a time (lines of the changed kernel):
- src/pe/back.py:49: needed; without it: E   concourse.bass_interp.WorkerRaceCondition: Worker process crashed during simulation: 1 (exit code 1), 2 (exit code 1), 3 (exit code 1), 4 (exit code 1), 5 (exit code 1), 6 (exit code 1), 7 (exit c
- src/pe/proj.py:15: needed; without it: E   concourse.bass_interp.WorkerRaceCondition: Worker process crashed during simulation: 1 (exit code 1), 2 (exit code 1), 3 (exit code 1), 4 (exit code 1), 5 (exit code 1), 6 (exit code 1), 7 (exit c

## Why

The change moved prepare into the front section and put its scratch tmp_e over sq1 in src/pe/plan.py. The pool waited for ro at 12, but norms for y2 reads sq1 on PE after rotate q2, so the first run reported RaceCondition. A pool wait for nr at 6 removed that report.

The next run gave PsumBankConflict on bank 7: add_bias had moved behind the nc.vector stores that increment h2, while close in src/pe/back.py still released pair 3 on h2. Releasing it on mv passed, and leaving out either edit failed again.

The first try slipped in that bank 7 had been checked within the back section only, whereas mlp.up writes it too.

In these runs, reuse of sq1's bytes and of bank 7 held where the order covered the old user's last access, and failed where it did not.

Read before the verdict: src/pe/plan.py:1-65, src/pe/front.py:1-80, src/pe/front.py:80-89, src/pe/proj.py:1-39, src/pe/qkv.py:1-80, src/pe/qkv.py:77-121, src/pe/load.py:1-46, src/pe/ln_m.py:1-80, src/pe/back.py:1-48, src/pe/ln_a.py:1-65, src/pe/config.py:1-9.
